# Will this change to a Trainium2 kernel pass its check?

The kernel runs 3 model parts in a row (internlm, longf, tinymoe) on the 8 cores of one Trainium2 chip. It is written with Tile and Bass and kept as a source tree under src/, which a build step joins into one file. The check builds it, runs it in the instruction-level simulator with the race detector on, and compares the outputs with a reference. The source before the change passes.

## The change

~~~diff
--- a/src/longf/near.py
+++ b/src/longf/near.py
@@ -56,9 +56,10 @@
         wide_chain(k, plan.near_down, pairs, False, True, [columns])
         copy(k.nc, engine, plan.near_part[:, columns], plan.near_down[:, columns])
     link.scatter(plan.near_parts[:], plan.near_part[:], "R t (S c) -> S t R c")
-def finish(k, link, plan):
+def sum_parts(k, link, plan):
     add_parts(k.nc, plan.near_total[:], plan.near_parts[:])
     link.gather(plan.near_sum[:], plan.near_total[:], "R t c -> S t R c")
+def finish(k, plan):
     norm(k, plan, plan.near_y[:], plan.near_sum[:].rearrange("t r c -> t (r c)"), "m")
     k.marks.marks[ARRIVED] = plan.first_stats
 
--- a/src/schedule.py
+++ b/src/schedule.py
@@ -80,7 +80,8 @@
             lambda: near.lift(k, p),
             lambda: near.begin_lower(k, p),
             lambda: near.lower(k, self.link, p),
-            lambda: near.finish(k, self.link, p),
+            lambda: near.sum_parts(k, self.link, p),
+            lambda: near.finish(k, p),
         )
         near_attention = (
             lambda: attention2.weigh(k, p, group),
--- a/src/score.py
+++ b/src/score.py
@@ -10,14 +10,13 @@
 X0 P0 H0 X1 P1 H1 Q0 N y2
 """
 LONGF = """
-X2 x1 U1@1 U2@1 U3@1 P2 H2 a0 n0 T4 a1 a2 V4 g0 g1
+X2 x1 U1@1 U2@1 U3@1 P2 H2 a0 n0 T4 a1 a2 V4 g0 g1 w0
 n1 x2 E1@2 O4 B M
-n2 n3 n4 n5 g2 g3 n6 Q1 U4@3 U0@3 Y0@3 E2@3 y9
+n2 n3 n4 n5 X3 P3 H3 n6 w1 g2 g3 t0 v0 n7 Q1 U4@3 U0@3 E2@3 Y0@3 y2
 """
 TINYMOE = """
-m0 w0 m1 L00 X3 L01 t0 m2 P3 L02 v0 w1 H3 L03 A0
-t1 w2 L10 v1 L11 t2 w3 L12 v2 L13 A1 Y1 t3 v3 Y2 W o0
-D0 L20 E3 Y3 L21 o1 L22 L23 D1 A2 E4 Y4 o2 D2
-L3 A3 D3 L4 A4 u0 u1 u2 d0 d1 d2 d3 d4 d5 o3 D4 Z0 o4 Z1 Z2
+m0 w2 m1 L00 t1 L01 v1 m2 L02 t2 L03 A0 w3 L10 v2 L11 L12 t3 L13 A1 v3 Y1 Y2 W o0
+D0 L20 L21 E3 Y3 o1 L22 L23 A2 D1 E4 Y4 o2 D2
+L3 A3 D3 u0 u1 u2 d0 d1 d2 d3 d4 d5 o3 L4 A4 o4 D4 Z0 Z1 Z2
 """
 
~~~

## Review

The change splits near.finish into sum_parts and finish and reorders the LONGF and TINYMOE scores. This read of src/schedule.py is to find out how the score tokens are turned into steps and how near steps are numbered.

~~~text
$ cat -n src/schedule.py | sed -n '1,80p'
1	import re
2	from contextlib import ExitStack
3	from src import score
4	from src.common.exchange import exchange
5	from src.common.pe import keep_warm
6	from src.common.program import Program
7	from src.common.types import F32, P
8	from src.internlm import attention as attention1
9	from src.internlm import loads as loads1
10	from src.internlm import output as output1
11	from src.internlm import qkv as qkv1
12	from src.internlm import tokens as tokens1
13	from src.internlm.config import STEPS as STEPS1
14	from src.internlm.config import TILES as TILES1
15	from src.internlm.plan import Plan as Plan1
16	from src.longf import attention as attention2
17	from src.longf import loads as loads2
18	from src.longf import near, own
19	from src.longf import qkv as qkv2
20	from src.longf import tokens as tokens2
21	from src.longf.plan import Plan as Plan2
22	from src.tinymoe import experts as experts3
23	from src.tinymoe import loads as loads3
24	from src.tinymoe import output as output3
25	from src.tinymoe import tokens as tokens3
26	from src.tinymoe.plan import Plan as Plan3
27	QUARTER = STEPS1 // 4
28	class Schedule:
29	    def __init__(self, k):
30	        self.k, self.core, self.pool_core = k, k.nc.sync.partition_id(), k.nc.gpsimd.partition_id()
31	        self.one, self.two, self.three = Plan1(k), Plan2(k), Plan3(k)
32	        self.links = ExitStack()
33	        self.link = self.mark = None
34	        self.steps = self.internlm() | self.longf() | self.tinymoe()
35	    def connect(self, outs, sends, stream=None):
36	        self.links.close()
37	        self.link = self.links.enter_context(exchange(self.k.tc, outs, sends, stream))
38	    def play(self, words):
39	        for word in words.split():
40	            name, numbers, mark = re.fullmatch(r"([A-Za-z])(\d*)(?:@(\d+))?", word).groups()
41	            self.mark = mark and int(mark)
42	            self.steps[name](*map(int, numbers))
43	    def load(self, loads):
44	        self.k.stream.load(loads, self.mark)
45	    def begin(self):
46	        self.load(loads1.first_loads(self.k, self.one))
47	        self.connect([t[:] for t in self.one.mix_all[:-1] + self.one.y_all[:-1]], 2 * (TILES1 - 1))
48	    def internlm(self):
49	        k, p = self.k, self.one
50	        return {
51	            "I": lambda: self.load(loads1.output_loads(k, p)),
52	            "R": lambda i: tokens1.statistics(k, p, i, self.pool_core),
53	            "F": lambda i: tokens1.flip_tokens(k, p, i),
54	            "G": lambda c: tokens1.fold_gain(k, p, c),
55	            "J": lambda i, q: qkv1.project(k, p, i, range(q * QUARTER, (q + 1) * QUARTER)),
56	            "K": lambda i: qkv1.flip_heads(k, p, i),
57	            "S": lambda i: attention1.weigh(k, p, i),
58	            "T": lambda i: attention1.flip_weights(k, p, i),
59	            "V": lambda i: attention1.mix_values(k, self.link, p, i),
60	            "O": lambda i: output1.project_out(k, self.link, p, i),
61	            "U": lambda i: output1.store_output(k, p, i),
62	        }
63	    def longf(self):
64	        k, p = self.k, self.two
65	        def flip_tokens(j):
66	            tokens2.keep_rows(k, p, self.one, j)
67	            tokens2.flip_tokens(k, p, self.one, j)
68	        def near_links():
69	            last = (self.one.mix_all[-1], self.one.y_all[-1])
70	            self.connect([t[:] for t in (p.near_mix_all, p.near_parts, p.near_sum, *last)], 5, "near")
71	        def last_links():
72	            arrivals = (p.mix_all, p.midT_all, p.parts, self.three.parts, self.three.y_all)
73	            self.connect([t[:] for t in arrivals] + [p.y_rows[:, :]], 6, "last")
74	        group = attention2.near_group()
75	        tile = attention2.tile_group
76	        near_steps = (
77	            lambda: near.begin_projection(k, p, self.one),
78	            lambda: near.end_projection(k, p),
79	            lambda: near.flip_mid(k, p),
80	            lambda: near.lift(k, p),
~~~

Each score token is a step name with digit arguments and an optional stream mark, and near_steps at line 76 is indexed by position likely. This read is to find which letter plays near_steps and what the tinymoe letters up to A do.

~~~text
$ cat -n src/schedule.py | sed -n '76,150p'
76	        near_steps = (
77	            lambda: near.begin_projection(k, p, self.one),
78	            lambda: near.end_projection(k, p),
79	            lambda: near.flip_mid(k, p),
80	            lambda: near.lift(k, p),
81	            lambda: near.begin_lower(k, p),
82	            lambda: near.lower(k, self.link, p),
83	            lambda: near.finish(k, self.link, p),
84	        )
85	        near_attention = (
86	            lambda: attention2.weigh(k, p, group),
87	            lambda: attention2.flip_weights(k, p, group),
88	            lambda: (attention2.mix_values(k, p, group, p.near_mix[:]), attention2.gather_near(self.link, p)),
89	        )
90	        own_steps = (
91	            lambda: attention2.scatter_own(self.link, p),
92	            lambda: own.project(k, p),
93	            lambda: own.gather_mid(k, self.link, p),
94	            lambda: own.scatter_parts(self.link, p),
95	            lambda: (own.finish(k, self.link, p), own.store_output(k, p)),
96	        )
97	        return {
98	            "x": lambda n: k.marks.mark(n),
99	            "C": lambda: k.consts.late(),
100	            "y": lambda n: keep_warm(k.nc, k.flips.take("warm", [P, 512], F32)[:], p.w_o[:, 0, 0:512], 2 * n),
101	            "N": lambda: near.constants(k, p),
102	            "g": lambda n: near.spread_norm(k, p, n),
103	            "X": flip_tokens,
104	            "P": lambda j: qkv2.project(k, p, j),
105	            "H": lambda j: qkv2.flip_heads(k, p, j),
106	            "Q": lambda n: (near_links, last_links)[n](),
107	            "q": lambda: self.load(loads2.head_loads(k, p, self.pool_core)),
108	            "b": lambda: self.load(loads2.bias_loads(k, p, self.core)),
109	            "r": lambda: self.load(loads2.row_loads(k, p)),
110	            "B": lambda: self.load(loads2.step_bias_loads(k, p)),
111	            "W": lambda: self.load(loads2.own_loads(k, p, self.core)),
112	            "w": lambda j: attention2.weigh(k, p, tile(j)),
113	            "t": lambda j: attention2.flip_weights(k, p, tile(j)),
114	            "v": lambda j: attention2.mix_values(k, p, tile(j), p.mix[:, j * 128 : (j + 1) * 128]),
115	            "a": lambda n: near_attention[n](),
116	            "n": lambda n: near_steps[n](),
117	            "o": lambda n: own_steps[n](),
118	            "u": lambda f: own.lift(k, p, f),
119	            "d": lambda s: own.lower(k, p, s),
120	        }
121	    def tinymoe(self):
122	        k, p = self.k, self.three
123	        rows = self.two.near_y[:]
124	        sums, hidden = {}, {}
125	        def lift(x, *quarters):
126	            for quarter in quarters or range(4):
127	                experts3.lift(k, p, x, quarter, sums.setdefault(x, []))
128	        def gate(x):
129	            hidden[x] = experts3.gate(k, p, x, sums[x])
130	        def lower(x):
131	            if x == 0:
132	                self.sums = experts3.output_banks(k)
133	            experts3.lower(k, p, x, hidden[x], self.sums)
134	        token_steps = (
135	            lambda: tokens3.flip_tokens(k, p, rows),
136	            lambda: tokens3.scales(k, p, rows),
137	            lambda: tokens3.factors(k, p),
138	        )
139	        last_steps = (
140	            lambda: (output3.partial(k, p, self.sums, rows), output3.scatter(self.link, p)),
141	            lambda: output3.gather(k, self.link, p),
142	            lambda: output3.store(k, p),
143	        )
144	        return {
145	            "M": lambda: self.load(loads3.small_loads(k, p)),
146	            "E": lambda x: self.load(loads3.lift_loads(k, p, x)),
147	            "Y": lambda x: self.load(loads3.lower_loads(k, p, x)),
148	            "m": lambda n: token_steps[n](),
149	            "L": lift,
150	            "A": gate,
~~~

The score shows X3, P3 and H3 moving from the TINYMOE section to between n5 and n6, and w0 moving ahead of n1. This read of near.py is to find which tiles and banks the near steps hold at those points.

~~~text
$ cat -n src/longf/near.py | sed -n '1,80p'
1	from src.common.consts import MASKED, keep
2	from src.common.evac import copy
3	from src.common.norms import add_parts, layer_norm
4	from src.common.pe import chain, cut, flip
5	from src.common.types import ALU, BF16, F32, FN, P
6	from src.longf.config import EPS, HIDDEN_STEPS, NEAR, NEAR_PARTS, NORMS, ROW_DOWN, ROW_NORMS, ROW_O, ROWS, STEPS, WIDTH, WINDOW, WORKERS
7	from src.longf.tokens import rows_of
8	ARRIVED = 3
9	COLUMNS = (slice(0, NEAR_PARTS[0]), slice(NEAR_PARTS[0], WIDTH))
10	BANKS = [NEAR, 2 * NEAR_PARTS[0]]
11	def constants(k, plan):
12	    nc = k.nc
13	    for n, pick in enumerate(plan.picks):
14	        nc.gpsimd.memset(pick[:], 1.0)
15	        keep(nc, pick[:], -2, ALU.is_equal, n * P - 1, 1, 0.0)
16	    nc.gpsimd.memset(plan.near_mask[:], 0.0)
17	    keep(nc, plan.near_mask[:], 1, ALU.is_ge, WINDOW - 1, -2, MASKED)
18	    keep(nc, plan.near_mask[:], -1, ALU.is_ge, WINDOW + 1, 2, MASKED)
19	def wide_chain(k, out, pairs, start, stop, banks=COLUMNS):
20	    for columns in banks:
21	        chain(k.nc, out[:, columns], [(lhsT, rhs[:, columns]) for lhsT, rhs in pairs], start=start, stop=stop)
22	def begin_projection(k, plan, before):
23	    out = plan.near_out = k.near.take("near_out", BANKS, F32)
24	    bias = (k.consts.row(ROW_O, ROWS, NEAR), plan.rows[:])
25	    wide_chain(k, out, [bias, *((pick[:], rows_of(before, n)) for n, pick in enumerate(plan.picks))], True, False)
26	def spread_norm(k, plan, n):
27	    for columns, engine in zip(COLUMNS, ("act", "dve")):
28	        out = k.sums.take("spread", [P, columns.stop - columns.start], F32)
29	        chain(k.nc, out[:], [(k.consts.row(ROW_NORMS + n, ROWS, P), plan.rows[:, columns])])
30	        copy(k.nc, engine, plan.norms[:, n, columns], out[:])
31	def norm(k, plan, out, z, which):
32	    gain, bias = (plan.norms[:NEAR, NORMS.index(f"{x}_{which}"), :] for x in "gb")
33	    plan.first_stats = layer_norm(k.nc, out, z, gain, bias, EPS, plan.scratch.take(), plan.near_wide[:], k.consts.half[:])
34	def end_projection(k, plan):
35	    wide_chain(k, plan.near_out, [(plan.near_mix_all[:, r, :], plan.w_o[:, r, :]) for r in range(WORKERS)], False, True)
36	    norm(k, plan, plan.near_mid[:], plan.near_out[:, 0:WIDTH], "a")
37	def flip_mid(k, plan):
38	    bank = k.flips.take("flip", [P, STEPS, NEAR], BF16)
39	    flip(k.nc, bank, cut(plan.near_mid[:]), k.consts.ident)
40	    copy(k.nc, "dve", plan.near_midT[:], bank[:])
41	def lift(k, plan):
42	    bank = k.sums.take("near_hidden", [P, HIDDEN_STEPS, NEAR], F32)
43	    ones = k.consts.ident[0:HIDDEN_STEPS, 0:HIDDEN_STEPS].unsqueeze(2).to_broadcast([HIDDEN_STEPS, HIDDEN_STEPS, NEAR])
44	    k.nc.tensor.matmul(bank[:], lhsT=plan.b_up[:], rhs=ones, start=True, stop=False)
45	    for f in range(HIDDEN_STEPS):
46	        pairs = [(plan.w_up[:, s, f * P : (f + 1) * P], plan.near_midT[:, s, :]) for s in range(STEPS)]
47	        chain(k.nc, bank[:, f, :], pairs, start=False, stop=f == HIDDEN_STEPS - 1)
48	    k.nc.scalar.activation(plan.near_hidden[:], bank[:], FN.Gelu_apprx_tanh)
49	def begin_lower(k, plan):
50	    out = plan.near_down = k.near.take("near_down", BANKS, F32)
51	    bias = (k.consts.row(ROW_DOWN, ROWS, NEAR, k.consts.eighth), plan.rows[:])
52	    wide_chain(k, out, [bias, (k.consts.eighth[:NEAR, :NEAR], plan.near_mid[:])], True, False)
53	def lower(k, link, plan):
54	    pairs = [(plan.near_hidden[:, f, :], plan.w_down[:, f, :]) for f in range(HIDDEN_STEPS)]
55	    for columns, engine in zip(COLUMNS, ("act", "dve")):
56	        wide_chain(k, plan.near_down, pairs, False, True, [columns])
57	        copy(k.nc, engine, plan.near_part[:, columns], plan.near_down[:, columns])
58	    link.scatter(plan.near_parts[:], plan.near_part[:], "R t (S c) -> S t R c")
59	def finish(k, link, plan):
60	    add_parts(k.nc, plan.near_total[:], plan.near_parts[:])
61	    link.gather(plan.near_sum[:], plan.near_total[:], "R t c -> S t R c")
62	    norm(k, plan, plan.near_y[:], plan.near_sum[:].rearrange("t r c -> t (r c)"), "m")
63	    k.marks.marks[ARRIVED] = plan.first_stats
~~~

This read of src/longf/attention.py is to find what w, t and v read, write and take from pools.

~~~text
$ cat -n src/longf/attention.py | sed -n '1,80p'
1	from dataclasses import dataclass
2	from src.common.evac import copy
3	from src.common.pe import chain, flip
4	from src.common.softmax import softmax
5	from src.common.types import BF16, F32, P
6	from src.longf.config import HEAD, HEADS, NEAR, NEAR_TILES, SCALE, TILES
7	@dataclass(frozen=True)
8	class Group:
9	    queries: slice
10	    count: int
11	    keys: range
12	def near_group():
13	    return Group(slice(1, 2 * NEAR, 2), NEAR, range(NEAR_TILES))
14	def tile_group(j):
15	    return Group(slice(j * P, (j + 1) * P), P, range(max(0, j - 1), min(TILES, j + 2)))
16	def masks(k, plan, group):
17	    if group.count == NEAR:
18	        return [(0, plan.near_mask)]
19	    own = group.queries.start // P
20	    return [(n * P, k.consts.since if key < own else k.consts.upto) for n, key in enumerate(group.keys) if key != own]
21	def score(k, plan, group, h):
22	    width = len(group.keys) * P
23	    out = k.scores.take("score2", [group.count, width], F32)
24	    mine = slice(h * HEAD, (h + 1) * HEAD)
25	    keys = plan.qkT[mine, 1, group.keys[0] * P : (group.keys[-1] + 1) * P]
26	    k.nc.tensor.matmul(out[:], lhsT=plan.qkT[mine, 0, group.queries], rhs=keys, start=True, stop=False)
27	    adds = masks(k, plan, group)
28	    for last, (at, mask) in enumerate(adds, 1):
29	        pair = (k.consts.ident[: group.count, : group.count], mask[:])
30	        chain(k.nc, out[:, at : at + mask.shape[-1]], [pair], start=False, stop=last == len(adds))
31	    return out
32	def weigh(k, plan, group):
33	    scores = [score(k, plan, group, h)[:] for h in range(HEADS)]
34	    tiles = plan.weighted[group] = [plan.weights.take() for _ in range(HEADS)]
35	    flat = [t[: group.count].rearrange("t j r -> t (j r)")[:, : len(group.keys) * P] for t in tiles]
36	    softmax(k.nc, flat, scores, SCALE, plan.small.take()[: group.count])
37	def flip_weights(k, plan, group):
38	    turned = []
39	    for h, engine in enumerate(("dve", "act")):
40	        bank = k.flips.take("flip", [P, len(group.keys), group.count], BF16)
41	        weights = plan.weighted[group][h]
42	        flip(k.nc, bank, [weights[: group.count, n, :] for n in range(len(group.keys))], k.consts.ident)
43	        turned.append(plan.weightsT.take())
44	        copy(k.nc, engine, turned[h][:, : len(group.keys), : group.count], bank[:])
45	    plan.weighted[group] = turned
46	def mix_values(k, plan, group, out):
47	    sums = k.sums.take("mix2", [P, group.count], F32)
48	    for h in range(HEADS):
49	        at = 2 * HEADS * HEAD + h * HEAD
50	        turned = plan.weighted[group][h]
51	        pairs = [(plan.qkv[:, key, at : at + HEAD], turned[:, n, : group.count]) for n, key in enumerate(group.keys)]
52	        chain(k.nc, sums[h * HEAD : (h + 1) * HEAD, :], pairs)
53	    copy(k.nc, "act", out, sums[:])
54	def gather_near(link, plan):
55	    link.gather(plan.near_mix_all[:], plan.near_mix[:], "R e t -> S e R t")
56	def scatter_own(link, plan):
57	    link.scatter(plan.mix_all[:], plan.mix[:], "R e (S t) -> S e R t")
~~~

This read of src/longf/plan.py is to find where the tiles of the second plan lie and which of them share memory.

~~~text
$ cat -n src/longf/plan.py | sed -n '1,80p'
1	from src.common.arena import D, Ring
2	from src.common.memory import BIASES, EARLY, GATHERED, LATE, WEIGHTS2, WORK, WORK_END, X_OWN, Y_ALL
3	from src.common.types import BF16, CORES, F32, P
4	from src.longf.config import HALF, HEADS, HIDDEN_STEPS, NEAR, NEAR_TILES, NORMS, OWN, QKV, ROWS, STEPS, TILES, TOKENS, WIDTH
5	class Plan:
6	    def __init__(self, k):
7	        a = k.arena
8	        s = k.area(WEIGHTS2, X_OWN)
9	        self.w_qkv = s.take("w2_qkv", [P, STEPS, QKV], BF16, "load-attn2")
10	        self.w_o = s.take("w2_o", [P, STEPS, WIDTH], BF16, "load-ffn2")
11	        self.w_up = s.take("w2_up", [P, STEPS, HIDDEN_STEPS * P], BF16, "load-ffn2")
12	        self.w_down = s.take("w2_down", [P, HIDDEN_STEPS, WIDTH], BF16, "load-ffn2")
13	        s = k.area(BIASES, WORK)
14	        self.rows = s.take("rows", [ROWS, WIDTH], BF16, "load-ffn2")
15	        self.b_up = s.take("b_up", [HIDDEN_STEPS, P], BF16, "load-ffn2")
16	        self._attention(k)
17	        self._near(k)
18	        self._own(k)
19	    def _attention(self, k):
20	        s = k.area(EARLY, LATE)
21	        self.weights = s.ring("weights2", [P, 3, P], BF16, 4, "attn2-crit2")
22	        self.weightsT = s.ring("weights2T", [P, 3, P], BF16, 4, "attn2-crit2")
23	        self.small = s.ring("small2", [P, 4, HEADS], F32, 4, "attn2-crit2")
24	        self.qkv = s.take("qkv2", [P, TILES, QKV], BF16, "attn2-crit2")
25	        self.qkT = s.take("qk2T", [P, 2, TOKENS], BF16, "attn2-crit2")
26	        s = k.area(WORK, WORK_END - 1760)
27	        self.mix = s.take("mix2", [P, TOKENS], BF16, "attn2-ffn2")
28	        self.mix_all = s.take("mix2_all", [P, CORES, OWN], BF16, "attn2-ffn2")
29	        self.near_wide = s.take("near_wide", [NEAR, WIDTH], BF16, "crit2")
30	        self.weighted, self.flipped = {}, {}
31	    def _near(self, k):
32	        s = k.area(LATE, LATE + 12_288)
33	        self.xT = s.ring("x2T", [P, STEPS, P], BF16, 2, "attn2")
34	        self.near_mix = s.take("near_mix", [P, NEAR], BF16, "attn2-crit2")
35	        self.near_mix_all = s.take("near_mix_all", [P, CORES, NEAR], BF16, "attn2-crit2")
36	        self.near_mask = s.take("near_mask", [NEAR, NEAR_TILES * P], BF16, "attn2-crit2")
37	        self.picks = [s.take("pick", [P, NEAR], BF16, "attn2-crit2") for _ in range(2)]
38	        self.near_hidden = s.take("near_hidden", [P, HIDDEN_STEPS, NEAR], BF16, "crit2")
39	        self.near_mid = s.take("near_mid", [NEAR, WIDTH], BF16, "crit2")
40	        self.near_midT = s.take("near_midT", [P, STEPS, NEAR], BF16, "crit2")
41	        self.near_part = s.take("near_part", [NEAR, WIDTH], BF16, "crit2")
42	        s = k.area(D + 1536, GATHERED)
43	        self.norms = s.take("norms", [P, len(NORMS), WIDTH], BF16, "attn2-ffn2")
44	        s = k.area(GATHERED, GATHERED + 12_288)
45	        columns = WIDTH // CORES
46	        self.near_parts = s.take("near_parts", [NEAR, CORES, columns], BF16, "attn2-crit2")
47	        self.near_sum = s.take("near_sum", [NEAR, CORES, columns], F32, "attn2-crit2")
48	        self.near_total = s.take("near_total", [NEAR, columns], F32, "crit2")
49	        self.xT_last = k.arena.sbuf("x2T_last", [P, STEPS, P], BF16, GATHERED + 10_240, "ffn2")
50	        s = k.area(WORK_END - 1760, WORK_END)
51	        self.near_y = s.take("near_y", [NEAR, WIDTH], BF16, "crit2-out")
52	        self.scratch = s.ring("scratch2", [P, 24], F32, 2, "crit2-ffn2")
53	    def _own(self, k):
54	        s = k.area(Y_ALL + 12_288, BIASES)
55	        self.part = s.take("part2", [P, CORES, STEPS, OWN], BF16, "ffn2")
56	        self.mid = s.take("mid2", [P, HALF], BF16, "ffn2")
57	        self.midT = s.take("mid2T", [P, STEPS, OWN], BF16, "ffn2")
58	        s = k.area(X_OWN, Y_ALL)
59	        self.sum = s.take("sum2", [P, HALF], F32, "ffn2")
60	        self.total = s.take("total2", [P, STEPS, OWN], BF16, "ffn2")
61	        s = k.area(WEIGHTS2, WEIGHTS2 + 4608)
62	        self.hidden = s.take("hidden2", [P, HIDDEN_STEPS, TOKENS], BF16, "ffn2-out")
63	        self.wide = s.take("wide2", [P, HALF], BF16, "ffn2-out")
64	        self.y = s.take("y2", [P, HALF], BF16, "ffn2-out")
65	        s = k.area(GATHERED + 12_288, GATHERED + 20_480)
66	        self.midT_all = s.take("mid2T_all", [P, CORES, STEPS, OWN], BF16, "attn2-ffn2")
67	        self.x_own = s.take("x2_own", [P, HALF], BF16, "attn2-ffn2")
68	        self.biases = s.take("biases", [P, HIDDEN_STEPS + STEPS], BF16, "attn2-ffn2")
69	        self.eighth = s.take("b_down_eighth", [P, STEPS], F32, "attn2-ffn2")
70	        s = k.area(D + 28_672, D + 36_864)
71	        self.parts = s.take("parts2", [P, CORES, STEPS * OWN], BF16, "attn2-ffn2")
72	        self.x_rows = k.nc.dram_tensor("x2_rows", [TOKENS, WIDTH], BF16)
73	        self.y_rows = k.nc.dram_tensor("y2_rows", [TOKENS, WIDTH], BF16)
~~~

The X, P and H steps move, and x2T_last stands in the GATHERED region. This read of src/longf/tokens.py is to find which step writes it.

~~~text
$ cat -n src/longf/tokens.py | sed -n '1,80p'
1	from src.common.evac import copy
2	from src.common.pe import cut, flip
3	from src.common.types import BF16, P
4	from src.longf.config import FIRST_TILE, SOURCE_CORES, STEPS, TILES
5	def rows_of(before, j):
6	    return before.y_all[FIRST_TILE + j][:, 0:SOURCE_CORES, :].rearrange("t r c -> t (r c)")
7	def keep_rows(k, plan, before, j):
8	    k.nc.sync.dma_start(out=plan.x_rows[j * P : (j + 1) * P, :], in_=rows_of(before, j))
9	def flip_tokens(k, plan, before, j):
10	    plan.flipped[j] = plan.xT_last if j == TILES - 1 else plan.xT.take()
11	    bank = k.flips.take("flip", [P, STEPS, P], BF16)
12	    flip(k.nc, bank, cut(rows_of(before, j)), k.consts.ident)
13	    copy(k.nc, "dve", plan.flipped[j][:], bank[:])
~~~

The near norm still follows the gather of near_sum, but the split lets other steps stand between them. This read of src/common/exchange.py is to find how sends and arrivals are counted.

~~~text
$ cat -n src/common/exchange.py | sed -n '1,80p'
1	from contextlib import contextmanager
2	from src.common.types import CHIP
3	class Exchange:
4	    def __init__(self, handle):
5	        self.handle, self.used = handle, 0
6	    def _send(self, out, src, **pattern):
7	        sem = self.handle.sems[self.used]
8	        self.used += 1
9	        got = self.handle.remote_dma_broadcast_einops(out, src, remote_sem=sem, **pattern)
10	        self.handle.wait_inc(sem, got, acquire=[out])
11	    def gather(self, out, src, pattern, **sizes):
12	        self._send(out, src, repeat=pattern, sizes=sizes)
13	    def scatter(self, out, src, pattern, **sizes):
14	        self._send(out, src, rearrange=pattern, sizes=sizes)
15	@contextmanager
16	def exchange(tc, outs, sends, stream=None):
17	    with tc.collective(replica_groups=CHIP, shared_outs=outs, sems=sends, stream=stream) as handle:
18	        yield Exchange(handle)
~~~

tokens.py line 10 puts tile 3 in x2T_last, and exchange.py takes one semaphore per send with a wait through wait_inc. This read of program.py is to find the bank pools.

~~~text
$ cat -n src/common/program.py | sed -n '1,60p'
1	from src.common.arena import END, SMALL, Area, Arena, Banks
2	from src.common.consts import Consts
3	from src.common.order import Marks
4	from src.common.stream import Stream
5	CONSTANTS_END = SMALL + 1088
6	class Program:
7	    def __init__(self, tc, ins, outs, stack):
8	        self.tc, self.nc, self.ins, self.outs = tc, tc.nc, ins, outs
9	        self.arena = Arena(tc, stack)
10	        self.consts = Consts(self.nc, Area(self.arena, SMALL, CONSTANTS_END))
11	        self.marks = Marks(self.nc)
12	        self.stream = Stream(tc, self.marks)
13	        self.flips = Banks(self.arena, [0, 1])
14	        self.pairs = Banks(self.arena, [2, 3])
15	        self.wide = Banks(self.arena, [2, 3, 4, 5], width=2)
16	        self.turns = Banks(self.arena, [5, 4])
17	        self.mixes = Banks(self.arena, [5])
18	        self.heads = Banks(self.arena, [6])
19	        self.outputs = Banks(self.arena, [7])
20	        self.near = Banks(self.arena, [2, 3], width=2)
21	        self.scores = Banks(self.arena, [4, 5])
22	        self.sums = Banks(self.arena, [6, 7])
23	        self.lifts = Banks(self.arena, [2, 3, 2, 3, 4, 5, 2, 3, 4, 5])
24	        self.lone = Banks(self.arena, [0])
25	        self.own = Banks(self.arena, [4, 5, 0])
26	    def area(self, start=CONSTANTS_END, end=END):
27	        return Area(self.arena, start, end)
~~~

Lift and gate of experts now follow other w, t and v steps. This read of src/tinymoe/experts.py is to find which banks they share with these steps.

~~~text
$ cat -n src/tinymoe/experts.py | sed -n '1,80p'
1	from src.common.pe import chain
2	from src.common.types import ALU, F32, FN, P
3	from src.tinymoe.config import BANK_COLUMNS, EXPERTS, HIDDEN_STEPS, STEPS, TOKENS, WIDTH
4	def lift(k, plan, x, quarter, sums):
5	    which, half = divmod(quarter, 2)
6	    if half == 0:
7	        sums.append(k.lifts.take("lift", [P, HIDDEN_STEPS, TOKENS], F32))
8	    w = (plan.gate, plan.up)[which][x]
9	    for f in (2 * half, 2 * half + 1):
10	        chain(k.nc, sums[which][:, f, :], [(w[:, s, f * P : (f + 1) * P], plan.hT[:, s, :]) for s in range(STEPS)])
11	def gate(k, plan, x, sums):
12	    nc = k.nc
13	    gated, lifted, hidden = plan.gated.take(), plan.lifted.take(), plan.hidden.take()
14	    wide = [P, HIDDEN_STEPS, TOKENS]
15	    nc.vector.tensor_tensor(gated[:], sums[0][:], plan.root[:].unsqueeze(1).to_broadcast(wide), ALU.mult)
16	    nc.scalar.activation(gated[:], gated[:], FN.Silu)
17	    nc.vector.tensor_tensor(lifted[:], sums[1][:], plan.factor[:, x, :].unsqueeze(1).to_broadcast(wide), ALU.mult)
18	    nc.vector.tensor_tensor(hidden[:], gated[:], lifted[:], ALU.mult)
19	    return hidden
20	def lower(k, plan, x, hidden, sums):
21	    for f in range(HIDDEN_STEPS):
22	        for c, bank in enumerate(sums):
23	            columns = plan.down[x][:, f, c * BANK_COLUMNS : (c + 1) * BANK_COLUMNS]
24	            first, last = (x, f) == (0, 0), (x, f) == (EXPERTS - 1, HIDDEN_STEPS - 1)
25	            k.nc.tensor.matmul(bank[:], lhsT=hidden[:, f, :], rhs=columns, start=first, stop=last)
26	def output_banks(k):
27	    return [k.arena.psum("down3", [TOKENS, BANK_COLUMNS], F32, bank) for bank in (1, 6, 7)][: WIDTH // BANK_COLUMNS]
~~~

E2@3 and Y0@3 swap places and E3, Y3 and E4 stay in the score at other distances. This read of src/tinymoe/plan.py is to find which bytes each expert's weights, hidden and token tiles take.

~~~text
$ cat -n src/tinymoe/plan.py | sed -n '1,80p'
1	from src.common.arena import A, B, C, D
2	from src.common.memory import GATHERED, WORK, WORK_END, Y_ALL
3	from src.common.types import BF16, CORES, F32, P
4	from src.tinymoe.config import COLUMNS, EXPERTS, HIDDEN, HIDDEN_STEPS, SOURCE_WIDTH, STEPS, TOKENS, WIDTH
5	MATRIX = 12_288
6	PLACES = (
7	    (A, "attn1-moe", A + 2 * MATRIX, "attn1-moe"),
8	    (B, "load-moe", B + 2 * MATRIX, "load-moe"),
9	    (C + MATRIX, "ffn2-moe", C, "moe"),
10	    (A, "moe2", A + 2 * MATRIX, "moe2"),
11	    (B, "moe2", B + 2 * MATRIX, "moe2"),
12	)
13	class Plan:
14	    def __init__(self, k):
15	        a = k.arena
16	        self.gate, self.up, self.down = [], [], []
17	        for lift, lift_life, lower, lower_life in PLACES:
18	            self.gate.append(a.sbuf("gate", [P, STEPS, HIDDEN], BF16, lift, lift_life))
19	            self.up.append(a.sbuf("up", [P, STEPS, HIDDEN], BF16, lift + MATRIX, lift_life))
20	            self.down.append(a.sbuf("down", [P, HIDDEN_STEPS, WIDTH], BF16, lower, lower_life))
21	        s = k.area(Y_ALL, Y_ALL + 12_288)
22	        self.hT = s.take("hT", [P, STEPS, TOKENS], BF16, "moe-moe2")
23	        self.root = s.take("root3", [P, TOKENS], F32, "moe-moe2")
24	        self.factor = s.take("factor", [P, EXPERTS, TOKENS], F32, "moe-moe2")
25	        self.gated = s.ring("gated", [P, HIDDEN_STEPS, TOKENS], F32, 2, "moe-moe2")
26	        self.lifted = s.ring("lifted", [P, HIDDEN_STEPS, TOKENS], F32, 2, "moe-moe2")
27	        self.hidden = s.ring("hidden3", [P, HIDDEN_STEPS, TOKENS], BF16, 2, "moe-moe2")
28	        s = k.area(WORK + 13_824, WORK_END - 1760)
29	        self.mean_square = s.take("mean_square3", [TOKENS, 1], F32, "moe")
30	        self.scale = s.take("scale3", [TOKENS, 1], F32, "moe")
31	        self.high = s.take("high", [TOKENS, 1], BF16, "moe")
32	        self.low = s.take("low", [TOKENS, 1], F32, "moe")
33	        self.scales = s.take("scales", [TOKENS, 2, TOKENS], BF16, "moe")
34	        self.junk = a.sbuf("junk3", [TOKENS, SOURCE_WIDTH], BF16, D, "moe")
35	        s = k.area(Y_ALL - 256, Y_ALL)
36	        self.gain = s.take("gain3", [P, STEPS // 2, 2], BF16, "attn2-moe2")
37	        self.gates = s.take("gates", [TOKENS, EXPERTS], BF16, "attn2-moe2")
38	        s = k.area(GATHERED, GATHERED + 10_240)
39	        self.parts = s.take("parts3", [TOKENS, CORES, COLUMNS], F32, "ffn2-out")
40	        self.y_all = s.take("y3_all", [TOKENS, CORES, COLUMNS], BF16, "ffn2-out")
41	        self.total = s.take("total3", [TOKENS, COLUMNS], BF16, "ffn2-out")
42	        self.part = a.sbuf("part3", [TOKENS, WIDTH], F32, C, "moe2-out")
~~~

Tile 3 of the rows comes from before.y_all, indexed by FIRST_TILE + j in tokens.py line 6. This read of src/internlm/output.py is to find the send that fills it and what U4 stores.

~~~text
$ cat -n src/internlm/output.py | sed -n '1,50p'
1	from src.common.pe import chain
2	from src.common.types import ALU, CORES, F32, P
3	from src.internlm.config import COLUMNS, QUERIES
4	def project_out(k, link, plan, i):
5	    out = k.outputs.take("proj", [P, COLUMNS], F32)
6	    heads = [(r, g) for r in range(CORES) for g in range(QUERIES)]
7	    chain(k.nc, out[:], [(plan.mix_all[i][:, r, g, :], plan.w_o[:, r, g, :]) for r, g in heads])
8	    y = plan.y.take()
9	    k.nc.vector.tensor_tensor(y[:], out[:], plan.x_own[:, i, :], ALU.add)
10	    link.gather(plan.y_all[i][:], y[:], "R t c -> S t R c")
11	def store_output(k, plan, i):
12	    rows = k.outs[0][i * P : (i + 1) * P, :]
13	    k.nc.sync.dma_start(out=rows, in_=plan.y_all[i][:].rearrange("t r c -> t (r c)"))
~~~

output.py line 10 gathers y into y_all[i] over the open exchange. This grep is to find each manual order, priority or no-dependency declaration in src, and each use of near_y, near_sum or finish that the split could miss.

~~~text
$ grep -rnE 'manual_schedule|no_dep|priority|add_manual_dep|near\.finish|near_sum|near_total|first_stats|near_y|xT_last|x_rows|TileContext|NEAR_PARTS =|^NEAR|^WIDTH|^OWN|WORKERS =|FIRST_TILE =' src
src/tinymoe/config.py:2:WIDTH = 1536
src/schedule.py:70:            self.connect([t[:] for t in (p.near_mix_all, p.near_parts, p.near_sum, *last)], 5, "near")
src/schedule.py:83:            lambda: near.finish(k, self.link, p),
src/schedule.py:123:        rows = self.two.near_y[:]
src/schedule.py:155:    with tc.manual_schedule():
src/internlm/config.py:2:WIDTH = 2048
src/common/order.py:9:        tc.add_manual_dep(instruction, self.marks[n].ins.name, info, reason=reason)
src/longf/tokens.py:8:    k.nc.sync.dma_start(out=plan.x_rows[j * P : (j + 1) * P, :], in_=rows_of(before, j))
src/longf/tokens.py:10:    plan.flipped[j] = plan.xT_last if j == TILES - 1 else plan.xT.take()
src/longf/config.py:2:WIDTH = 768
src/longf/config.py:6:WORKERS = 6
src/longf/config.py:11:OWN = TOKENS // 8
src/longf/config.py:16:FIRST_TILE = 1
src/longf/config.py:18:NEAR = 96
src/longf/config.py:19:NEAR_TILES = 3
src/longf/config.py:20:NEAR_PARTS = (512, 256)
src/longf/near.py:33:    plan.first_stats = layer_norm(k.nc, out, z, gain, bias, EPS, plan.scratch.take(), plan.near_wide[:], k.consts.half[:])
src/longf/near.py:60:    add_parts(k.nc, plan.near_total[:], plan.near_parts[:])
src/longf/near.py:61:    link.gather(plan.near_sum[:], plan.near_total[:], "R t c -> S t R c")
src/longf/near.py:62:    norm(k, plan, plan.near_y[:], plan.near_sum[:].rearrange("t r c -> t (r c)"), "m")
src/longf/near.py:63:    k.marks.marks[ARRIVED] = plan.first_stats
src/longf/plan.py:47:        self.near_sum = s.take("near_sum", [NEAR, CORES, columns], F32, "attn2-crit2")
src/longf/plan.py:48:        self.near_total = s.take("near_total", [NEAR, columns], F32, "crit2")
src/longf/plan.py:49:        self.xT_last = k.arena.sbuf("x2T_last", [P, STEPS, P], BF16, GATHERED + 10_240, "ffn2")
src/longf/plan.py:51:        self.near_y = s.take("near_y", [NEAR, WIDTH], BF16, "crit2-out")
src/longf/plan.py:72:        self.x_rows = k.nc.dram_tensor("x2_rows", [TOKENS, WIDTH], BF16)
src/longf/loads.py:31:        src = plan.x_rows[bass.ds(core * OWN, OWN), h * HALF : (h + 1) * HALF]
~~~

schedule.py line 155 puts the whole score under manual_schedule, so engine orders follow the score; the grep showed near_sum read at near.py line 62 and finish called at schedule.py line 83, which the change rewrites.

## Verdict

1. The change splits near.finish into n6 (sum, gather) and n7 (norm, mark 3), moves X3 P3 H3 and w0, w1, t0, v0 earlier, and reorders experts and o4.
2. X3 used to run after Q1. It now reads y_all[4] inside the near link; exchange.py line 10 names that tile in acquire, and O4 precedes X3.
3. x2T_last starts at GATHERED + 10240. The near tiles before it take 1536 + 3072 + 384 = 4992 bytes, so they share nothing.
4. Rings weights2 and weights2T have four slots, two per group. t0 precedes w2, t1 precedes w3, v0 precedes t2, v1 precedes t3. Each slot is read before reuse.
5. PSUM: scores use banks 4 and 5, near tiles 2 and 3. L2 takes 4 and 5 after w3; A2 precedes u0; L4 follows d5. D0 takes 1, 6 and 7 after t3 and v3.
6. hidden3 has two slots: D0 precedes A2, D1 precedes A3, D2 precedes A4. E3 follows A0; E4 and Y4 follow D1.
7. The last link sends in the order o0, o2, o3, o4, Z0, Z1: six, as declared, likely alike on each core. Mark 3 exists before its loads.
8. The weightiest risk is a blocked engine under manual_schedule. X3 waits for O4, which is earlier; no later step feeds an earlier one in the steps read. Softmax and the collective's handshake code were not read and stay open, but likely hold.

Forecast: passes.

## The check

~~~text
tile_stack_internlm_longf_tinymoe.py: 36 modules, 1157 lines
Relative error of output 0 in the simulator: 3.731e-03
Relative error of output 1 in the simulator: 7.224e-03
Relative error of output 2 in the simulator: 8.281e-03
1 passed
~~~

## What the pass rests on

The result is 1 passed. The order w1 before t0 is new in score.py, so the four slots of the ring weights2 carry it. This grep is to find what Tile does with a tile placed by offset on the bytes of a tile that is still to be read.

~~~text
$ grep -rnE 'offset|overlap|same bytes|released? (when|after|before|at)' lib/concourse/tile_rust.pyi
(library or docs, not printed)
~~~

This grep is to find what the Tile page says on offsets, reuse of the bytes of a live tile and the slot deadlock.

~~~text
$ grep -rnE 'offset=|released|slot|deadlock' docs/trainium-docs/programming-models/02-tile.md
(library or docs, not printed)
~~~

02-tile.md line 48 showed that, for a tile placed with offset=, the first write is held back until overlapping tiles that were written before it have had their last use. Line 206 says of a manual_schedule region that the compile stops with a deadlock when the pool slot an instruction needs is freed only by one written after it on its own engine. The stub grep did not settle it. The question is whether D0 ahead of v3 closes such a cycle on the PE.

The score keeps v3 ahead of D0. D0 takes the down3 banks from the list 1, 6 and 7 and starts sums that stop only with expert 4, in D4, and are passed to the partial step of Z0. v3 takes one bank of k.sums, 6 or 7, for mix2. With D0 first, the matmuls of v3 must wait for the last use of down3, which needs the matmuls of D4, and these stand behind v3 on the PE under manual_schedule. Tile's scheduler should find that cycle at the build.

~~~diff
--- a/src/score.py
+++ b/src/score.py
@@ -15,8 +15,8 @@
 n2 n3 n4 n5 X3 P3 H3 n6 w1 g2 g3 t0 v0 n7 Q1 U4@3 U0@3 E2@3 Y0@3 y2
 """
 TINYMOE = """
-m0 w2 m1 L00 t1 L01 v1 m2 L02 t2 L03 A0 w3 L10 v2 L11 L12 t3 L13 A1 v3 Y1 Y2 W o0
-D0 L20 L21 E3 Y3 o1 L22 L23 A2 D1 E4 Y4 o2 D2
+m0 w2 m1 L00 t1 L01 v1 m2 L02 t2 L03 A0 w3 L10 v2 L11 L12 t3 L13 A1 D0 v3 Y1 Y2 W o0
+L20 L21 E3 Y3 o1 L22 L23 A2 D1 E4 Y4 o2 D2
 L3 A3 D3 u0 u1 u2 d0 d1 d2 d3 d4 d5 o3 L4 A4 o4 D4 Z0 Z1 Z2
 """
 
~~~

Likely a deadlock at the build: Tile's scheduler should report a tile slot that is never released, with mix2 of v3 waiting for a down3 bank; the simulator should not run.

~~~text
tile_stack_internlm_longf_tinymoe.py: 36 modules, 1157 lines
E   concourse.bass_interp.DeadlockException: Deadlock detected!
E   Tile down_84_198 (needed by I-2596, InstRemoteWaitInc from src/common/stream.py:19) is waiting for a slot of tag 'down_84' (without tag= or offset=, a tile's tag is its name) of pool 'arena' (bufs=1); live tiles on the bytes of that tag's free slots: qkv2_43_157, weights2T_299_1815, weights2T_301_1820.
E   Tile mix2_308_1868 (needed by I-1869, InstMatmult from src/common/pe.py:6) is waiting for a slot of tag 'mix2_308' (without tag= or offset=, a tile's tag is its name) of pool 'banks' (bufs=1); live tiles on the bytes of that tag's free slots: down3_307_1855.
E   If tiles on the same bytes must be live at the same time, give one of them other bytes, for example with offset= or a larger ring window.
Core 0 deadlocked waiting for tile slot down_84_198 (space=SB, bytes=1572864, tag=Some("down_84_arena_97")) in I-2596
Core 0 deadlocked waiting for tile slot mix2_308_1868 (space=PSUM, bytes=262144, tag=Some("mix2_308_banks_100")) in I-1869
(cores stuck: [0]; every core's waits and its program are in check.log)
1 failed
~~~

## Why

The changed kernel passed, but that run does not isolate why the earlier X3, P3, H3, w0, w1, t0 and v0 hold. The one break tests an order that src/score.py keeps: v3 ahead of D0. D0 takes the down3 banks 1, 6 and 7, whose sums run on to D4 and are read in Z0; v3 takes bank 6 or 7 for mix2. With D0 moved ahead of v3 (and of Y1, Y2, W and o0), the build deadlocked: mix2_308, needed by a matmul, waited for bytes on which down3_307 was live, while the matmuls of D4 stood behind v3 in the score. In these runs, under manual_schedule, the score with D0 ahead of v3 deadlocked at the build, while the scores before and after the change, both with v3 ahead of D0, passed.

Read before the verdict: src/schedule.py:1-80, src/schedule.py:76-150, src/longf/near.py:1-80, src/longf/attention.py:1-80, src/longf/plan.py:1-80, src/longf/tokens.py:1-80, src/common/exchange.py:1-80, src/common/program.py:1-60, src/tinymoe/experts.py:1-80, src/tinymoe/plan.py:1-80, src/internlm/output.py:1-50.
